# Will this change to a Trainium2 kernel pass its check?

The kernel runs 3 model parts in a row (electra, cnx2, lstm) on the 8 cores of one Trainium2 chip. It is written with Tile and Bass and kept as a source tree under src/, which a build step joins into one file. The check builds it, runs it in the instruction-level simulator with the race detector on, and compares the outputs with a reference. The source before the change passes.

## The change

~~~diff
--- a/src/cnx2/ffn.py
+++ b/src/cnx2/ffn.py
@@ -8,10 +8,10 @@
 def up(env, s, b):
     nc, a, pe, act, dve, pool = env.nc, env.arena, s.pe, s.act, s.dve, s.pool
     s.need(nc.tensor, f"c_wup{b}")
-    for k in range(KT):
+    for k in range(KT if b == 0 else 0):
         heat(env, s.take((k // 2, k % 2)), 1)
     ps = [s.take(bank)[:, PAD:PAD + POS] for bank in UP]
-    heat(env, a.banks[3][:, 0, :], 4)
+    heat(env, a.banks[3][:, 0, :], 0 if b == 0 else 3)
     hall = [a[f"c_hall{h}"][:].rearrange("p r (k t) -> p r k t", k=HK) for h in range(2)]
     def part(m, h):
         for i in range(HK):
--- a/src/common/heat.py
+++ b/src/common/heat.py
@@ -1,5 +1,5 @@
 def heat(env, bank, n):
-    nc, a = env.nc, env.arena
+    nc, a, mm = env.nc, env.arena, None
     for _ in range(n):
         mm = nc.tensor.matmul(bank, lhsT=a["ones"][:], rhs=a["heat"][:], start=True, stop=True)
     return mm
--- a/src/electra/rows.py
+++ b/src/electra/rows.py
@@ -7,7 +7,7 @@
 from src.electra.config import D, EPS, HEADS, KEEP
 Act = mybir.ActivationFunctionType
 HALF = D // 2
-def between(env, s):
+def between(env, s, loads):
     nc, a, vec, x1, pool = env.nc, env.arena, env.arena["e_vec"], env.arena["e_x1"], s.pool
     columns.turn(env, s, "e_stage", 16, (0, 1), "col_a")
     edge_masks(env, s)
@@ -15,6 +15,7 @@
     s.note("e_x1", (pool, pool(nc.gpsimd.tensor_tensor(out=x1[:], in0=a["e_res"][:], in1=vec[:, 0, :], op=Op.add))))
     pool(nc.gpsimd.tensor_tensor(out=a["e_bias"][:], in0=vec[:, 2, :], in1=vec[:, 3, :], op=Op.add))
     s.done(pool, pool.n, "e_res", "e_bias")
+    env.stream.issue_pool(s, loads)
     prepare.cols(env, s, 0, (0, 1))
     prepare.diagonals(env, s, 0, 0, 3)
 def normalize(env, s, parts, residual):
--- a/src/lstm/layer.py
+++ b/src/lstm/layer.py
@@ -1,12 +1,13 @@
+from src.common.heat import heat
 from src.lstm import prepare, rows
-from src.lstm.config import GROUP, STEPS
+from src.lstm.config import GROUP, SLOTS, STEPS
 from src.lstm.post import Post
 from src.lstm.recur import Recurrence
 PLAN = {
-    4: ["0.project"], 5: ["0.share_x", "0.stats"], 6: ["0.turn"], 8: ["1.project"], 9: ["1.share_x", "1.stats"], 10: ["1.turn"], 11: ["0.up"],
+    4: ["0.project"], 5: ["0.share_x", "0.stats"], 6: ["0.turn"], 7: ["0.up"], 8: ["0.down", "1.project"], 9: ["0.share_parts", "1.share_x", "1.stats"],
+    10: ["0.total", "1.turn"], 11: ["0.share_out", "1.up"],
 }
-TAIL = ["2.project", "0.down", "2.share_x", "0.share_parts", "1.up", "2.stats", "2.turn", "1.down", "1.share_parts", "2.up", "0.total", "2.down", "2.share_parts",
-        "0.share_out", "1.total", "1.share_out", "2.total", "2.share_out"]
+TAIL = ["2.project", "2.share_x", "1.down", "1.share_parts", "2.stats", "2.turn", "2.up", "1.total", "2.down", "2.share_parts", "1.share_out", "2.total", "2.share_out"]
 SENDS = ("share_x", "share_parts", "share_out")
 def run(env, s):
     posts, rec = [Post(env, s, g) for g in range(3)], Recurrence(env, s)
@@ -43,8 +44,12 @@
     rec.cell(i)
     if i + 1 < STEPS:
         rec.bias(i + 1)
-        rec.gates_x(i + 1)
+        rec.gates_x(i + 1, range(0, 8))
     rec.share(i)
+    if i + 1 < STEPS:
+        rec.gates_x(i + 1, range(8, SLOTS))
+    if i < 4 or i in (5, 9):
+        heat(env, s.take((3, 0)), 4)
     for name in names:
         if name.split(".")[1] not in SENDS:
             stage(posts, name)
@@ -52,8 +57,8 @@
         rows.turn(env, s, i)
     if i in (1, 2, 7):
         posts[{1: 0, 2: 1, 7: 2}[i]].residual()
-    if i == 3:
+    if i == 1:
         prepare.mlp_bias(env, s)
-    if i in (3, 5, 7):
-        prepare.mlp_gain(env, s, range(2 * (i - 3), 2 * (i - 1)))
+    if i in (2, 3, 4, 5, 6, 7):
+        prepare.mlp_gain(env, s, range(2 * (i - 2), 2 * (i - 1)))
 
--- a/src/lstm/loads.py
+++ b/src/lstm/loads.py
@@ -12,8 +12,8 @@
 def w_in(env):
     src = env.ins["lstm_w_in"].rearrange("(k p) (g u) -> p k g u", p=128, g=4)[:, :, :, bass.ds(env.pid["sp"] * UNITS, UNITS)]
     return [Load("l_win", env.arena["l_win"][:, 6 * h:6 * h + 6, g, :], src[:, 6 * h:6 * h + 6, g, :]) for g in range(4) for h in range(2)]
-def w_back(env):
-    src = env.ins["lstm_w_back"].rearrange("(r s q) (g u) -> s g r q u", r=8, s=SLOTS, q=16, g=4)[:, :, :, :, bass.ds(env.pid["sp"] * UNITS, UNITS)]
+def w_back(env, queue="sp"):
+    src = env.ins["lstm_w_back"].rearrange("(r s q) (g u) -> s g r q u", r=8, s=SLOTS, q=16, g=4)[:, :, :, :, bass.ds(env.pid[queue] * UNITS, UNITS)]
     return [Load("l_wback", env.arena["l_wback"][:, s, g, :], src[s, g]) for s in range(SLOTS) for g in range(4)]
 def mlp_small(env):
     a, ins = env.arena, env.ins
--- a/src/lstm/recur.py
+++ b/src/lstm/recur.py
@@ -13,23 +13,23 @@
         return self.env.arena.banks[0][:, i % 2, 0:G]
     def gates(self, i, lhs, w, slots, start=False, stop=False):
         ps = self.bank(i)
-        for c in range(slots):
+        for c in slots:
             for j in range(CT):
                 mm = self.env.nc.tensor.matmul(ps[BATCH * j:BATCH * j + BATCH, :].rearrange("p (g v) -> p g v", g=4), lhsT=lhs(c),
-                                               rhs=w(c)[:, :, V * j:V * j + V], start=start and c == 0, stop=stop and c == slots - 1)
+                                               rhs=w(c)[:, :, V * j:V * j + V], start=start and c == 0, stop=stop and c == SLOTS - 1)
         return mm
     def bias(self, i):
         a = self.env.arena
         self.s.take((0, i % 2))
-        return self.gates(i, lambda c: a["part"][:], lambda c: a["l_bin"][:], 1, start=True)
-    def gates_x(self, i, stop=False):
+        return self.gates(i, lambda c: a["part"][:], lambda c: a["l_bin"][:], [0], start=True)
+    def gates_x(self, i, slots=range(SLOTS), stop=False):
         a = self.env.arena
-        return self.gates(i, lambda c: a["y1t"][:, c % 6, BATCH * i:BATCH * i + BATCH], lambda c: a["l_win"][:, c, :, :], SLOTS, stop=stop)
+        return self.gates(i, lambda c: a["y1t"][:, c % 6, BATCH * i:BATCH * i + BATCH], lambda c: a["l_win"][:, c, :, :], slots, stop=stop)
     def gates_h(self, i, stop=True):
         a, nc = self.env.arena, self.env.nc
         if i in self.arrived:
             self.mails[(i - 1) % 2].arrived.hold(nc.tensor, self.arrived[i])
-        mm = self.gates(i, lambda c: a["l_hT"][:, i, BATCH * c:BATCH * c + BATCH], lambda c: a["l_wback"][:, weight_slot(c), :, :], SLOTS, stop=stop)
+        mm = self.gates(i, lambda c: a["l_hT"][:, i, BATCH * c:BATCH * c + BATCH], lambda c: a["l_wback"][:, weight_slot(c), :, :], range(SLOTS), stop=stop)
         self.ready = self.s.pe(mm) if stop else None
     def cell(self, i):
         env, s, nc, a = self.env, self.s, self.env.nc, self.env.arena
--- a/src/schedule.py
+++ b/src/schedule.py
@@ -28,8 +28,8 @@
     issue(s, eloads.second(env) + mixed(wide[0:5], thin[0:10]))
     qkv.run(env, s)
     attend.run(env, s)
-    rows.between(env, s)
-    issue(s, eloads.third(env) + cloads.weights(env, 0) + mixed(cloads.weights(env, 1), thin[10:16]) + mixed(wide[5:], thin[16:]) + lloads.initial(env),
+    rows.between(env, s, lloads.w_back(env, "pool")[10:28])
+    issue(s, eloads.third(env) + cloads.weights(env, 0) + mixed(cloads.weights(env, 1), thin[28:34]) + mixed(wide[5:], thin[34:]) + lloads.initial(env),
           gate=s.board["e_mixR"][0])
     marks = rows.mix_out(env, s)
     hid = ffn.up(env, s, marks)
~~~

## Review

The diff adds a call env.stream.issue_pool in src/electra/rows.py and reorders PLAN and TAIL in src/lstm/layer.py. Where are issue_pool, mlp_gain, mlp_bias, w_back, l_wback, l_win and the heat function defined and used in src/?

~~~text
$ grep -rnE 'issue_pool|mlp_gain|mlp_bias|w_back|l_wback|l_win|heat\(|mlp_small|lloads\.' src
src/electra/rows.py:36:    heat(env, s.take((0, 0)), 8)
src/electra/leave.py:10:    heat(env, s.take((1, 0)), 5)
src/electra/ffn.py:15:    heat(env, s.take((1, 0)), 5)
src/electra/attend.py:43:        heat(env, ps, 2)
src/electra/qkv.py:57:    heat(env, s.take((3, 1)), 4)
src/cnx2/response.py:17:    heat(env, bank, 6)
src/cnx2/conv.py:36:    heat(env, s.take((2, 0)), 3)
src/cnx2/finish.py:23:    heat(env, s.take((3, 0)), 8)
src/cnx2/ffn.py:12:        heat(env, s.take((k // 2, k % 2)), 1)
src/cnx2/ffn.py:14:    heat(env, a.banks[3][:, 0, :], 4)
src/schedule.py:26:    env.stream.issue_pool(s, eloads.rows(env), columns.loads(env, "e_stage", eloads.vectors(env)), cloads.small(env, 0), cloads.small(env, 1), lloads.state(env))
src/schedule.py:27:    wide, thin = lloads.w_in(env), lloads.w_back(env)
src/schedule.py:32:    issue(s, eloads.third(env) + cloads.weights(env, 0) + mixed(cloads.weights(env, 1), thin[10:16]) + mixed(wide[5:], thin[16:]) + lloads.initial(env),
src/schedule.py:40:    return lloads.mlp_small(env) + lloads.mlp(env)
src/common/stream.py:20:    def issue_pool(self, s, *groups):
src/common/constants.py:19:    heat(env, s.take((0, 1)), 9)
src/common/heat.py:1:def heat(env, bank, n):
src/lstm/recur.py:27:        return self.gates(i, lambda c: a["y1t"][:, c % 6, BATCH * i:BATCH * i + BATCH], lambda c: a["l_win"][:, c, :, :], SLOTS, stop=stop)
src/lstm/recur.py:32:        mm = self.gates(i, lambda c: a["l_hT"][:, i, BATCH * c:BATCH * c + BATCH], lambda c: a["l_wback"][:, weight_slot(c), :, :], SLOTS, stop=stop)
src/lstm/recur.py:64:        s.done(s.pe, s.pe.n, "l_hT", "l_wback", "l_win", "y1t", "l_bin", "part", "l_h")
src/lstm/layer.py:28:        env.stream.hold(nc.tensor, "l_bin", "l_win", "l_wback")
src/lstm/layer.py:56:        prepare.mlp_bias(env, s)
src/lstm/layer.py:58:        prepare.mlp_gain(env, s, range(2 * (i - 3), 2 * (i - 1)))
src/lstm/plan.py:3:RECUR = [("l_win", (128, SLOTS, 4, UNITS), BF16), ("l_wback", (128, SLOTS, 4, UNITS), BF16)]
src/lstm/prepare.py:23:def mlp_bias(env, s):
src/lstm/prepare.py:32:def mlp_gain(env, s, ks):
src/lstm/loads.py:14:    return [Load("l_win", env.arena["l_win"][:, 6 * h:6 * h + 6, g, :], src[:, 6 * h:6 * h + 6, g, :]) for g in range(4) for h in range(2)]
src/lstm/loads.py:15:def w_back(env):
src/lstm/loads.py:16:    src = env.ins["lstm_w_back"].rearrange("(r s q) (g u) -> s g r q u", r=8, s=SLOTS, q=16, g=4)[:, :, :, :, bass.ds(env.pid["sp"] * UNITS, UNITS)]
src/lstm/loads.py:17:    return [Load("l_wback", env.arena["l_wback"][:, s, g, :], src[s, g]) for s in range(SLOTS) for g in range(4)]
src/lstm/loads.py:18:def mlp_small(env):
~~~

The grep gave the places: mlp_bias and mlp_gain are in src/lstm/prepare.py from line 23, issue_pool at src/common/stream.py:20. Following the moved mlp_gain and mlp_bias steps of the layer.py hunk: which tiles do they read and write in src/lstm/prepare.py, and which waits guard the loads they read?

~~~text
$ cat -n src/lstm/prepare.py | sed -n '1,60p'
1	from src.common import columns, fold
2	from src.common.arena import BF16
3	from src.lstm.config import BATCH, SLOTS, V, weight_slot
4	def initial(env, s, bank):
5	    nc, a = env.nc, env.arena
6	    env.stream.hold(nc.gpsimd, "l_h0")
7	    h0 = a["l_h0p"][:].rearrange("b (s c) -> b s c", s=SLOTS)
8	    m = s.pool(nc.gpsimd.tensor_copy(out=h0.rearrange("b s (r q) -> b s r q", r=8), in_=a["l_h0"][:].rearrange("b (r s q) -> b s r q", r=8, q=16)))
9	    s.done(s.pool, m, "l_h0", "l_h0p")
10	    ps = s.take(bank).bitcast(BF16)
11	    s.pool.hold(nc.tensor, m)
12	    for c in range(SLOTS):
13	        mm = nc.tensor.transpose(ps[:, BATCH * c:BATCH * c + BATCH], h0[:, weight_slot(c), :], a["ident"][0:BATCH, 0:BATCH])
14	    m = s.pe(mm)
15	    s.pe.hold(nc.vector, m)
16	    m2 = s.dve(nc.vector.tensor_copy(out=a["l_hT"][:, 0, :], in_=ps[:, 0:SLOTS * BATCH]))
17	    s.give(bank, s.dve, m2)
18	    env.stream.hold(nc.vector, "l_c0")
19	    last = s.dve(nc.vector.tensor_copy(out=a["l_gc"][:, V:2 * V], in_=a["l_c0"][:]))
20	    s.note("l_start", (s.dve, last))
21	    s.done(s.pe, m, "l_h0p")
22	    s.done(s.dve, last, "l_c0")
23	def mlp_bias(env, s):
24	    nc, a, col = env.nc, env.arena, env.arena["l_col"]
25	    columns.turn(env, s, "l_stage", 27, (3, 1), "l_col", "l_colb")
26	    env.stream.hold(nc.tensor, "l_wmup")
27	    s.need(nc.tensor, "l_colb")
28	    m = fold.bias(env, s, a["l_wmup"], SLOTS, 3, a["l_colb"][:, 12:24], col[:, 24:27], a["l_bmup"][:], (3, 1))
29	    s.note("l_bmup", (s.dve, m))
30	    s.done(s.pe, s.pe.n, "l_colb")
31	    s.dve.hold(nc.gpsimd, m)
32	def mlp_gain(env, s, ks):
33	    m = fold.gain(env, s, env.arena["l_wmup"], env.arena["l_col"], ks, s.pool)
34	    s.note("l_wmup", (s.pool, m))
35	    s.done(s.pool, m, "l_wmup", "l_col")
~~~

prepare.py lines 32 to 35 showed mlp_gain rescaling l_wmup through fold.gain with s.pool and noting the count under l_wmup; lines 26 to 31 showed mlp_bias holding the l_wmup load. The layer.py hunk moves 0.up to step 7 and the last mlp_gain also sits at step 7. In which order does src/lstm/layer.py emit the stages and mlp_gain within one step?

~~~text
$ cat -n src/lstm/layer.py | sed -n '1,60p'
1	from src.lstm import prepare, rows
2	from src.lstm.config import GROUP, STEPS
3	from src.lstm.post import Post
4	from src.lstm.recur import Recurrence
5	PLAN = {
6	    4: ["0.project"], 5: ["0.share_x", "0.stats"], 6: ["0.turn"], 8: ["1.project"], 9: ["1.share_x", "1.stats"], 10: ["1.turn"], 11: ["0.up"],
7	}
8	TAIL = ["2.project", "0.down", "2.share_x", "0.share_parts", "1.up", "2.stats", "2.turn", "1.down", "1.share_parts", "2.up", "0.total", "2.down", "2.share_parts",
9	        "0.share_out", "1.total", "1.share_out", "2.total", "2.share_out"]
10	SENDS = ("share_x", "share_parts", "share_out")
11	def run(env, s):
12	    posts, rec = [Post(env, s, g) for g in range(3)], Recurrence(env, s)
13	    rows.gather(env, s)
14	    for i in range(STEPS):
15	        step(env, s, rec, posts, i)
16	    rec.close()
17	    rec.mails[(STEPS - 1) % 2].arrived.hold(env.nc.vector, rec.arrived[STEPS])
18	    posts[2].keep(STEPS - 1)
19	    for name in TAIL:
20	        stage(posts, name)
21	    return posts
22	def stage(posts, name):
23	    g, what = name.split(".")
24	    getattr(posts[int(g)], what)()
25	def step(env, s, rec, posts, i):
26	    nc, names = env.nc, PLAN.get(i, [])
27	    if i == 0:
28	        env.stream.hold(nc.tensor, "l_bin", "l_win", "l_wback")
29	        s.need(nc.tensor, "part", "l_start")
30	        rec.bias(0)
31	        rec.gates_h(0, stop=False)
32	        s.need(nc.tensor, "y1t_first")
33	        rec.ready = s.pe(rec.gates_x(0, stop=True))
34	        s.need(nc.tensor, "y1t")
35	    else:
36	        rec.gates_h(i)
37	        for e in (nc.vector, nc.gpsimd):
38	            rec.mails[(i - 1) % 2].arrived.hold(e, rec.arrived[i])
39	        posts[(i - 1) // GROUP].keep(i - 1)
40	    for name in names:
41	        if name.split(".")[1] in SENDS:
42	            stage(posts, name)
43	    rec.cell(i)
44	    if i + 1 < STEPS:
45	        rec.bias(i + 1)
46	        rec.gates_x(i + 1)
47	    rec.share(i)
48	    for name in names:
49	        if name.split(".")[1] not in SENDS:
50	            stage(posts, name)
51	    if i in (0, 1, 2):
52	        rows.turn(env, s, i)
53	    if i in (1, 2, 7):
54	        posts[{1: 0, 2: 1, 7: 2}[i]].residual()
55	    if i == 3:
56	        prepare.mlp_bias(env, s)
57	    if i in (3, 5, 7):
58	        prepare.mlp_gain(env, s, range(2 * (i - 3), 2 * (i - 1)))
~~~

The lines of prepare.py showed l_wmup written by mlp_gain and noted in line 34, and the diff moves 0.up to step 7. Which lines in src/ name l_wmup, and which of them read it or wait on its note?

~~~text
$ grep -rnE 'l_wmup|def up|def gain|def residual|def stage' src
src/electra/ffn.py:12:def up(env, s, marks):
src/cnx2/finish.py:11:def residual(env, s, b):
src/cnx2/ffn.py:8:def up(env, s, b):
src/common/fold.py:12:def gain(env, s, w, col, ks, line):
src/lstm/layer.py:22:def stage(posts, name):
src/lstm/plan.py:4:MLP = [("l_wmup", (128, SLOTS, MID), BF16), ("l_wmdown", (128, 3, H), BF16), ("l_wo", (128, SLOTS, UNITS), BF16)]
src/lstm/prepare.py:26:    env.stream.hold(nc.tensor, "l_wmup")
src/lstm/prepare.py:28:    m = fold.bias(env, s, a["l_wmup"], SLOTS, 3, a["l_colb"][:, 12:24], col[:, 24:27], a["l_bmup"][:], (3, 1))
src/lstm/prepare.py:33:    m = fold.gain(env, s, env.arena["l_wmup"], env.arena["l_col"], ks, s.pool)
src/lstm/prepare.py:34:    s.note("l_wmup", (s.pool, m))
src/lstm/prepare.py:35:    s.done(s.pool, m, "l_wmup", "l_col")
src/lstm/post.py:26:    def residual(self):
src/lstm/post.py:98:    def up(self, ms=range(3)):
src/lstm/post.py:101:        s.need(nc.tensor, "l_wmup")
src/lstm/post.py:106:                mm = nc.tensor.matmul(ps, lhsT=a["l_wmup"][:, k, 128 * m:128 * m + 128], rhs=a["l_nT"][:, self.g % 2, k, :], start=k == 0, stop=k == SLOTS - 1)
src/lstm/post.py:110:        s.done(s.pe, s.pe.n, "l_nT", "l_wmup")
src/lstm/loads.py:28:    out += [Load("l_wmup", a["l_wmup"][:, 3 * h:3 * h + 3, :], up[:, 3 * h:3 * h + 3, :]) for h in range(4)]
~~~

layer.py lines 48 to 58 emit the non-send stages of a step before that step's mlp_gain, so the moved 0.up at step 7 precedes the last mlp_gain there; the l_wmup grep gave post.py:101 as its need and post.py:106 as the matmul reader. What does post.up wait on and which k does it read in src/lstm/post.py?

~~~text
$ cat -n src/lstm/post.py | sed -n '60,125p'
60	        m = self.x_mail.send(self.env, self.a["l_xall"][:, self.g % 2, :, :], self.a["l_xs"][:], "repeat", "R p f -> S p R f")
61	        self.note("xall", self.x_mail.arrived, m)
62	        self.s.done(self.x_mail.arrived, m, "l_xall")
63	        self.note("x_sent", self.x_mail.sent, self.x_mail.sent.n)
64	        self.s.done(self.x_mail.sent, self.x_mail.sent.n, "l_xs")
65	    def stats(self):
66	        a, nc, s = self.a, self.nc, self.s
67	        x, mv = a["l_xall"][:, self.g % 2, :, :].rearrange("p r f -> p (r f)"), a["l_mv"][:, self.g % 2, :]
68	        self.need(nc.vector, "xall")
69	        for i in range(3):
70	            norm.row_chunk_stats(self.env, s, a["l_stats"][:], i, x[:, 512 * i:512 * i + 512])
71	        m = norm.row_scale(self.env, s, a["l_stats"][:], 3, mv, EPS, root="pool")
72	        self.note("scale", s.pool, m)
73	        s.done(s.dve, s.dve.n, "l_xall", "l_stats", "l_mv")
74	        s.done(s.pool, m, "l_mv", "half")
75	    def turn(self):
76	        a, nc, s = self.a, self.nc, self.s
77	        x, mv = a["l_xall"][:, self.g % 2, :, :].rearrange("p r f -> p (r f)"), a["l_mv"][:, self.g % 2, :]
78	        self.need(nc.vector, "scale")
79	        for h in range(2):
80	            m = norm.row_normal(self.env, s, a["l_nx"][:, 768 * h:768 * h + 768], x[:, 768 * h:768 * h + 768], mv)
81	            s.dve.hold(nc.tensor, m)
82	            ps = s.take((2, h)).bitcast(BF16)
83	            for c in range(6):
84	                mm = nc.tensor.transpose(ps[:, 128 * c:128 * c + 128], a["l_nx"][:, 768 * h + 128 * c:768 * h + 128 * c + 128], a["ident"][:])
85	            m = s.pe(mm)
86	            out, src = a["l_nT"][:, self.g % 2, 6 * h:6 * h + 6, :], ps[:, 0:768].rearrange("p (c r) -> p c r", c=6)
87	            if h == 0:
88	                s.pe.hold(nc.scalar, m)
89	                self.note("nT0_", s.act, s.act(nc.scalar.activation(out, src, Act.Copy)))
90	                s.give((2, 0), s.act, s.act.n)
91	            else:
92	                s.pe.hold(nc.vector, m)
93	                self.note("nT1_", s.dve, s.dve(nc.vector.tensor_copy(out=out, in_=src)))
94	                s.give((2, 1), s.dve, s.dve.n)
95	        s.done(s.pe, s.pe.n, "l_nx", "ident")
96	        s.done(s.act, s.act.n, "l_nT")
97	        s.done(s.dve, s.dve.n, "l_nT", "l_nx", "l_mv", "l_xall")
98	    def up(self, ms=range(3)):
99	        a, nc, s = self.a, self.nc, self.s
100	        self.need(nc.tensor, "nT0_", "nT1_")
101	        s.need(nc.tensor, "l_wmup")
102	        s.need(nc.scalar, "l_bmup")
103	        for m in ms:
104	            ps = s.take((3, 0))[:, ROWS * m:ROWS * m + ROWS]
105	            for k in range(SLOTS):
106	                mm = nc.tensor.matmul(ps, lhsT=a["l_wmup"][:, k, 128 * m:128 * m + 128], rhs=a["l_nT"][:, self.g % 2, k, :], start=k == 0, stop=k == SLOTS - 1)
107	            s.pe.hold(nc.scalar, s.pe(mm))
108	            self.note("hid", s.act, s.act(nc.scalar.activation(a["l_hid"][:, m, :], ps, Act.Relu, bias=a["l_bmup"][:, m:m + 1])))
109	            s.give((3, 0), s.act, s.act.n)
110	        s.done(s.pe, s.pe.n, "l_nT", "l_wmup")
111	        s.done(s.act, s.act.n, "l_hid", "l_bmup")
112	    def down(self, ns=range(3)):
113	        a, nc, s = self.a, self.nc, self.s
114	        self.need(nc.tensor, "hid")
115	        self.env.stream.hold(nc.tensor, "l_wmdown")
116	        for e in (nc.scalar, nc.vector):
117	            self.sent_before("p_sent", e)
118	        for n in ns:
119	            bank = ((3, 1), (2, 0), (2, 1))[n]
120	            ps = s.take(bank)
121	            for m in range(3):
122	                mm = nc.tensor.matmul(ps, lhsT=a["l_hid"][:, m, :], rhs=a["l_wmdown"][:, m, 512 * n:512 * n + 512], start=m == 0, stop=m == 2)
123	            m = s.pe(mm)
124	            out = a["l_psend"][:, 512 * n:512 * n + 512]
125	            if n == 1:
~~~

The same layer.py order leaves open which part of l_wmup the last mlp_gain rewrites; prepare.py line 33 passes ks to fold.gain, and the def grep placed that at src/common/fold.py:12. Does fold.gain write w in place for each k of ks, and does it hold its engine on any earlier reader of w?

~~~text
$ cat -n src/common/fold.py | sed -n '1,40p'
1	from concourse.alu_op_type import AluOpType as Op
2	def bias(env, s, w, kt, mt, col, b_up, out, bank):
3	    nc, ps = env.nc, s.take(bank)
4	    for m in range(mt):
5	        for k in range(kt):
6	            mm = nc.tensor.matmul(ps[:, m:m + 1], lhsT=w[:, k, 128 * m:128 * m + 128], rhs=col[:, k:k + 1], start=k == 0, stop=k == kt - 1)
7	    m = s.pe(mm)
8	    s.pe.hold(nc.vector, m)
9	    m = s.dve(nc.vector.tensor_tensor(out=out, in0=ps[:, 0:mt], in1=b_up, op=Op.add))
10	    s.give(bank, s.dve, m)
11	    return m
12	def gain(env, s, w, col, ks, line):
13	    eng = env.nc.gpsimd if line is s.pool else env.nc.vector
14	    for k in ks:
15	        m = line(eng.tensor_scalar(out=w[:, k, :], in0=w[:, k, :], scalar1=col[:, k:k + 1], scalar2=None, op0=Op.mult))
16	    return m
~~~

The post.py grep gave s.need(nc.tensor, "l_wmup") at line 101 and prepare.py line 34 notes each mlp_gain under the same name. Where are need, note, done, take, give and hold defined, and what are SLOTS, STEPS, GROUP and MID in src/?

~~~text
$ grep -rnE 'def (need|note|done|take|give|hold|issue|issue_pool|__call__)|board|SLOTS.*= |STEPS.*= |GROUP.*= |MID.*= ' src
src/electra/ffn.py:10:GROUP = 4
src/electra/ffn.py:58:            if half == 0 and k % GROUP == 0:
src/schedule.py:33:          gate=s.board["e_mixR"][0])
src/common/lines.py:5:    def __call__(self, inst):
src/common/lines.py:9:    def hold(self, engine, mark):
src/common/lines.py:13:        self.env, self.done_at, self.board, self.credit = env, done, {}, {}
src/common/lines.py:15:    def done(self, line, mark, *names):
src/common/lines.py:22:    def note(self, name, *marks):
src/common/lines.py:23:        self.board[name] = marks
src/common/lines.py:24:    def need(self, engine, *names):
src/common/lines.py:26:            for line, mark in self.board[name]:
src/common/lines.py:32:    def give(self, bank, line, mark):
src/common/lines.py:34:    def take(self, bank):
src/common/stream.py:10:    def issue(self, s, loads, queue=None, gate=None):
src/common/stream.py:20:    def issue_pool(self, s, *groups):
src/common/stream.py:30:    def hold(self, engine, *names, first=None):
src/lstm/config.py:1:STEPS, BATCH, H = 12, 32, 1536
src/lstm/config.py:3:SLOTS = 12
src/lstm/config.py:4:MID = 384
src/lstm/config.py:5:GROUP = 4
src/lstm/post.py:12:    def note(self, key, line, m):
src/lstm/post.py:14:    def need(self, engine, *keys):
src/build.py:175:    def needs(a, b, seen):  # whether loading a needs b loaded first
~~~

fold.py lines 14 to 15 rewrite w[:, k, :] in place with no hold, post.py lines 105 to 106 read each k below SLOTS, 12 by config.py:3, and line 101 needs l_wmup, whose note lines.py:23 overwrites. Hazards: l_wmup slots 10 and 11 lose their order; the issue_pool call may block gpsimd; bank (3, 0) is taken more. What do need, done, give and take wait on in src/common/lines.py?

~~~text
$ cat -n src/common/lines.py | sed -n '1,45p'
1	from contextlib import contextmanager
2	class Line:
3	    def __init__(self, tc, name, step=1, fresh=False):
4	        self.sem, self.step, self.n, self.name = tc.alloc_semaphore(name, fresh=fresh), step, 0, name
5	    def __call__(self, inst):
6	        inst.then_inc(self.sem, self.step)
7	        self.n += self.step
8	        return self.n
9	    def hold(self, engine, mark):
10	        engine.wait_ge(self.sem, mark)
11	class Section:
12	    def __init__(self, env, done):
13	        self.env, self.done_at, self.board, self.credit = env, done, {}, {}
14	        self.pe, self.act, self.dve, self.pool = env.lines
15	    def done(self, line, mark, *names):
16	        whole = [self.env.arena[n][:] if isinstance(n, str) else self.env.arena.pair_of(n) for n in names]
17	        self.done_at.setdefault((line.sem, mark), []).extend(whole)
18	    def close_lines(self):
19	        for line in (*self.env.lines, *self.env.transfers):
20	            if line.n:
21	                self.done_at.setdefault((line.sem, line.n), [])
22	    def note(self, name, *marks):
23	        self.board[name] = marks
24	    def need(self, engine, *names):
25	        for name in names:
26	            for line, mark in self.board[name]:
27	                line.hold(engine, mark)
28	    def meet(self, *engines):
29	        for engine in engines:
30	            for line in self.env.lines:
31	                line.hold(engine, line.n)
32	    def give(self, bank, line, mark):
33	        self.credit[bank] = (line, mark)
34	    def take(self, bank):
35	        if bank in self.credit:
36	            line, mark = self.credit.pop(bank)
37	            line.hold(self.env.nc.tensor, mark)
38	        return self.env.arena.banks[bank[0]][:, bank[1], :]
39	@contextmanager
40	def section(env, name):
41	    done = {}
42	    with env.tc.tile_critical(name=name, done=done):
43	        sec = Section(env, done)
44	        yield sec
45	        sec.close_lines()
~~~

lines.py answered: need waits on the marks last noted on the board, done only records end marks, take waits on the last give of a bank, and section line 42 wraps it in tile_critical. Layer.py line 54 puts residual for step 7 between 0.up and mlp_gain. Do residual or keep in src/lstm/post.py make gpsimd wait on a tensor or scalar mark that 0.up sets?

~~~text
$ cat -n src/lstm/post.py | sed -n '1,59p'
1	from concourse import bass, mybir
2	from concourse.alu_op_type import AluOpType as Op
3	from src.common import norm
4	from src.common.arena import BF16
5	from src.common.exchange import Mail
6	from src.lstm.config import BATCH, EPS, H, ROWS, SLOTS, UNITS, weight_slot
7	Act = mybir.ActivationFunctionType
8	class Post:
9	    def __init__(self, env, s, g):
10	        self.env, self.s, self.g, self.a, self.nc = env, s, g, env.arena, env.nc
11	        self.x_mail, self.p_mail, self.o_mail = (Mail(env, f"l_{n}{g}") for n in ("x", "p", "o"))
12	    def note(self, key, line, m):
13	        self.s.note(f"{key}{self.g}", (line, m))
14	    def need(self, engine, *keys):
15	        self.s.need(engine, *(f"{key}{self.g}" for key in keys))
16	    def sent_before(self, key, engine):
17	        if self.g:
18	            self.s.need(engine, f"{key}{self.g - 1}")
19	    def keep(self, step):
20	        a, i = self.a, step % 4
21	        if i == 0 and self.g:
22	            self.s.need(self.nc.vector, f"l_tr_read{self.g - 1}")
23	        src = a["l_hT"][:, step + 1, :].rearrange("p (c b) -> p c b", b=BATCH)
24	        self.note("kept", self.s.dve, self.s.dve(self.nc.vector.tensor_copy(out=a["l_tr"][:, :, BATCH * i:BATCH * i + BATCH], in_=src)))
25	        self.s.done(self.s.dve, self.s.dve.n, "l_tr", "l_hT")
26	    def residual(self):
27	        a, g = self.a, self.g
28	        src = a["l_y1r"][:, g, bass.ds(self.env.pid["pool"] % 4 * UNITS, UNITS)]
29	        self.s.need(self.nc.gpsimd, f"l_y1r{g}")
30	        self.env.stream.hold(self.nc.gpsimd, "l_bo")
31	        if g == 2:
32	            self.s.need(self.nc.gpsimd, "x_sent0")
33	        self.note("xres", self.s.pool, self.s.pool(self.nc.gpsimd.tensor_tensor(out=a["l_xres"][:, g % 2, :], in0=src, in1=a["l_bo"][:], op=Op.add)))
34	        self.s.done(self.s.pool, self.s.pool.n, "l_y1r", "l_bo", "l_xres")
35	    def project(self):
36	        a, nc, s, g = self.a, self.nc, self.s, self.g
37	        ps, xo = s.take((2, 0))[:, 0:UNITS], a["l_xo"][:, g, :]
38	        self.need(nc.tensor, "kept")
39	        self.env.stream.hold(nc.tensor, "l_wo")
40	        for c in range(SLOTS):
41	            mm = nc.tensor.matmul(ps, lhsT=a["l_tr"][:, c, :], rhs=a["l_wo"][:, weight_slot(c), :], start=c == 0, stop=c == SLOTS - 1)
42	        m = s.pe(mm)
43	        s.pe.hold(nc.vector, m)
44	        self.note("l_tr_read", s.pe, m)
45	        self.need(nc.vector, "xres")
46	        x = s.dve(nc.vector.tensor_tensor(out=xo, in0=ps, in1=a["l_xres"][:, g % 2, :], op=Op.add))
47	        s.give((2, 0), s.dve, x)
48	        s.dve.hold(nc.gpsimd, x)
49	        self.sent_before("x_sent", nc.gpsimd)
50	        self.env.stream.hold(nc.gpsimd, "l_bmd")
51	        c = s.pool(nc.gpsimd.tensor_copy(out=a["l_xs"][:], in_=xo))
52	        self.note("xs", s.pool, c)
53	        s.pool.hold(nc.gpsimd, c)
54	        self.note("xo", s.pool, s.pool(nc.gpsimd.tensor_tensor(out=xo, in0=xo, in1=a["l_bmd"][:], op=Op.add)))
55	        s.done(s.pe, m, "l_tr", "l_wo")
56	        s.done(s.dve, x, "l_xres", "l_xo")
57	        s.done(s.pool, s.pool.n, "l_xo", "l_xs", "l_bmd")
58	    def share_x(self):
59	        self.need(self.nc.gpsimd, "xs")
~~~

Lines 26 to 34 of post.py showed residual waiting on l_y1r, the l_bo load and, for group 2, x_sent0, which line 63 notes from a send; no mark of up is among them. The diff also moves the gates_x call around rec.share. In src/lstm/recur.py, what do cell and share make gpsimd wait on before the step 7 gain?

~~~text
$ cat -n src/lstm/recur.py | sed -n '1,66p'
1	from concourse import mybir
2	from concourse.alu_op_type import AluOpType as Op
3	from src.common.arena import BF16
4	from src.common.exchange import Mail
5	from src.lstm.config import BATCH, CT, SLOTS, V, weight_slot
6	Act = mybir.ActivationFunctionType
7	G = 4 * V
8	class Recurrence:
9	    def __init__(self, env, s):
10	        self.env, self.s, self.mails = env, s, [Mail(env, f"l_h{i}") for i in range(2)]
11	        self.arrived, self.updated = {}, {}
12	    def bank(self, i):
13	        return self.env.arena.banks[0][:, i % 2, 0:G]
14	    def gates(self, i, lhs, w, slots, start=False, stop=False):
15	        ps = self.bank(i)
16	        for c in range(slots):
17	            for j in range(CT):
18	                mm = self.env.nc.tensor.matmul(ps[BATCH * j:BATCH * j + BATCH, :].rearrange("p (g v) -> p g v", g=4), lhsT=lhs(c),
19	                                               rhs=w(c)[:, :, V * j:V * j + V], start=start and c == 0, stop=stop and c == slots - 1)
20	        return mm
21	    def bias(self, i):
22	        a = self.env.arena
23	        self.s.take((0, i % 2))
24	        return self.gates(i, lambda c: a["part"][:], lambda c: a["l_bin"][:], 1, start=True)
25	    def gates_x(self, i, stop=False):
26	        a = self.env.arena
27	        return self.gates(i, lambda c: a["y1t"][:, c % 6, BATCH * i:BATCH * i + BATCH], lambda c: a["l_win"][:, c, :, :], SLOTS, stop=stop)
28	    def gates_h(self, i, stop=True):
29	        a, nc = self.env.arena, self.env.nc
30	        if i in self.arrived:
31	            self.mails[(i - 1) % 2].arrived.hold(nc.tensor, self.arrived[i])
32	        mm = self.gates(i, lambda c: a["l_hT"][:, i, BATCH * c:BATCH * c + BATCH], lambda c: a["l_wback"][:, weight_slot(c), :, :], SLOTS, stop=stop)
33	        self.ready = self.s.pe(mm) if stop else None
34	    def cell(self, i):
35	        env, s, nc, a = self.env, self.s, self.env.nc, self.env.arena
36	        ps, gc, m2 = self.bank(i), a["l_gc"], a["l_m"]
37	        iff, o = a["l_if"][:, i % 2, :], a["l_o"][:, i % 2, :]
38	        s.pe.hold(nc.scalar, self.ready)
39	        s.act(nc.scalar.activation(gc[:, 0:V], ps[:, 2 * V:3 * V], Act.Tanh))
40	        m = s.act(nc.scalar.activation(iff, ps[:, 0:2 * V], Act.Sigmoid))
41	        s.act.hold(nc.vector, m)
42	        p = s.dve(nc.vector.tensor_tensor(out=m2[:], in0=iff, in1=gc[:], op=Op.mult))
43	        s.give((0, i % 2), s.act, s.act(nc.scalar.activation(o, ps[:, 3 * V:4 * V], Act.Sigmoid)))
44	        s.dve.hold(nc.vector, p)
45	        u = s.dve(nc.vector.tensor_tensor(out=gc[:, V:2 * V], in0=m2[:, 0:V], in1=m2[:, V:2 * V], op=Op.add))
46	        s.dve.hold(nc.scalar, u)
47	        t = s.act(nc.scalar.activation(a["l_tc"][:], gc[:, V:2 * V], Act.Tanh))
48	        s.act.hold(nc.vector, t)
49	        self.updated[i] = s.dve(nc.vector.tensor_tensor(out=a["l_h"][:], in0=o, in1=a["l_tc"][:], op=Op.mult))
50	    def share(self, i):
51	        env, s, nc, a = self.env, self.s, self.env.nc, self.env.arena
52	        pt, hs, mail = s.take((1, i % 2))[0:V, :].bitcast(BF16)[:, 0:128], a["l_hs"][:, i % 2, :], self.mails[i % 2]
53	        s.dve.hold(nc.tensor, self.updated[i])
54	        m = s.pe(nc.tensor.transpose(pt, a["l_h"][:], a["ident"][:]))
55	        s.pe.hold(nc.vector, m)
56	        mail.sent.hold(nc.vector, mail.sent.n)
57	        m = s.dve(nc.vector.tensor_copy(out=hs, in_=pt))
58	        s.give((1, i % 2), s.dve, m)
59	        s.dve.hold(nc.gpsimd, m)
60	        dst = a["l_hT"][:, i + 1, :].rearrange("p (k f) -> p k f", k=3)
61	        self.arrived[i + 1] = mail.send(env, dst, hs, "repeat", "R (k q) f -> S (R q) k f", k=3, q=16)
62	    def close(self):
63	        s = self.s
64	        s.done(s.pe, s.pe.n, "l_hT", "l_wback", "l_win", "y1t", "l_bin", "part", "l_h")
65	        s.done(s.act, s.act.n, "l_if", "l_o", "l_gc", "l_tc")
66	        s.done(s.dve, s.dve.n, "l_if", "l_o", "l_gc", "l_m", "l_tc", "l_h", "l_hs")
~~~

recur.py lines 51 to 61 showed share holding gpsimd on the l_hs copy, whose tensor mark comes from the transpose at line 54, emitted ahead of 0.up; cell emits nothing on gpsimd. One other open hazard is the rows.py hunk's issue_pool of l_wback loads. In src/common/stream.py, what does issue_pool wait on, and how does hold count loads issued from two queues?

~~~text
$ cat -n src/common/stream.py | sed -n '1,60p'
1	RING = 12
2	LOADED = 16
3	class Load:
4	    def __init__(self, name, dst, src):
5	        self.name, self.dst, self.src = name, dst, src
6	class Stream:
7	    def __init__(self, env):
8	        self.env, self.at, self.own, self.here = env, 0, 0, {}
9	        self.ring = [env.tc.alloc_semaphore(f"load{i}") for i in range(RING)]
10	    def issue(self, s, loads, queue=None, gate=None):
11	        eng = queue or self.env.nc.sync
12	        if gate and loads:
13	            gate[0].hold(eng, gate[1])
14	        for load in loads:
15	            slot, turn = self.at % RING, self.at // RING
16	            self.at += 1
17	            if turn:
18	                eng.wait_ge(self.ring[slot], LOADED * turn)
19	            self.start(s, eng, load, self.ring[slot], LOADED * (turn + 1))
20	    def issue_pool(self, s, *groups):
21	        for group in groups:
22	            self.own += 1
23	            sem = self.env.tc.alloc_semaphore(f"pload{self.own}")
24	            for load in group:
25	                self.start(s, self.env.nc.gpsimd, load, sem, LOADED * len(group))
26	    def start(self, s, eng, load, sem, count):
27	        eng.dma_start(out=load.dst, in_=load.src).then_inc(sem, LOADED)
28	        self.here.setdefault(load.name, {})[sem.num] = (sem, count)
29	        s.done_at.setdefault((sem, count), []).append(self.env.arena[load.name][:])
30	    def hold(self, engine, *names, first=None):
31	        for name in names:
32	            for sem, count in [*self.here[name].values()][:first]:
33	                engine.wait_ge(sem, count)
~~~

stream.py lines 20 to 33 showed issue_pool waiting on no semaphore, using a fresh pload semaphore, and hold waiting on each semaphore recorded for a name, so two queues for l_wback are both counted. Whether the old gate guarded l_wback memory is still open. In src/schedule.py, in which section are thin loads issued, and how do the sections follow one another?

~~~text
$ cat -n src/schedule.py | sed -n '1,75p'
1	from src.cnx2 import layer as cnx2
2	from src.cnx2 import loads as cloads
3	from src.cnx2 import prepare as cprep
4	from src.common import columns, constants, exchange
5	from src.common.lines import section
6	from src.common.map import place
7	from src.electra import attend, ffn, leave, qkv, rows
8	from src.electra import loads as eloads
9	from src.lstm import layer as lstm
10	from src.lstm import loads as lloads
11	from src.lstm import prepare
12	from src.lstm import rows as lrows
13	def mixed(wide, thin):
14	    n, out = -(-len(thin) // len(wide)), []
15	    for i, load in enumerate(wide):
16	        out += [load, *thin[n * i:n * i + n]]
17	    return out
18	def electra(env, s):
19	    issue = env.stream.issue
20	    x, small = eloads.first(env)
21	    issue(s, x)
22	    issue(s, small, queue=env.nc.scalar)
23	    constants.build(env, s, 3072)
24	    exchange.hello(env, s)
25	    env.read_core_index()
26	    env.stream.issue_pool(s, eloads.rows(env), columns.loads(env, "e_stage", eloads.vectors(env)), cloads.small(env, 0), cloads.small(env, 1), lloads.state(env))
27	    wide, thin = lloads.w_in(env), lloads.w_back(env)
28	    issue(s, eloads.second(env) + mixed(wide[0:5], thin[0:10]))
29	    qkv.run(env, s)
30	    attend.run(env, s)
31	    rows.between(env, s)
32	    issue(s, eloads.third(env) + cloads.weights(env, 0) + mixed(cloads.weights(env, 1), thin[10:16]) + mixed(wide[5:], thin[16:]) + lloads.initial(env),
33	          gate=s.board["e_mixR"][0])
34	    marks = rows.mix_out(env, s)
35	    hid = ffn.up(env, s, marks)
36	    cprep.cols(env, s, 1, (2, 0))
37	    prepare.initial(env, s, (2, 1))
38	    cprep.diagonals(env, s, 0, 3, 7)
39	    leave.turn(env, s, ffn.down(env, s, hid))
40	    return lloads.mlp_small(env) + lloads.mlp(env)
41	def run(env):
42	    place(env.arena)
43	    constants.identity(env)
44	    with section(env, "main") as s:
45	        left = electra(env, s)
46	        cnx2.run(env, s, left)
47	        posts = lstm.run(env, s)
48	        banks = [b[:] for b in env.arena.banks]
49	        for line in (s.pe, s.act, s.dve):
50	            s.done(line, line.n, *banks)
51	    leave.store(env)
52	    lrows.store(env)
53	    for p in posts:
54	        p.store()
~~~

schedule.py line 44 showed one section around all three layers, and lines 28 to 33 the thin loads, the second part gated on e_mixR. What that gate protects in l_wback stays open, as placement was not read. The l_wmup hazard is decided by lines read. Does the check of the changed kernel report two unordered accesses to l_wmup?

## Verdict

1. The layer.py hunk moves 0.up from step 11 to step 7 and splits mlp_gain into pairs of slots, so step 7 still scales slots 10 and 11 (range(2 * 5, 2 * 6)).
2. layer.py lines 48 to 50 emit a step's stages before mlp_gain at lines 57 to 58. So 0.up precedes the last gain.
3. Before, 0.up at step 11 came after the step 7 gain, and s.need at post.py:101 took that gain's mark. Now need takes the step 6 mark, which covers slots 0 to 9 (lines.py:22-27).
4. post.py:105-106 read slots 0 to 11 on nc.tensor. fold.py:14-15 rewrite slots 10 and 11 in place on gpsimd, with no hold.
5. In the other direction, residual (post.py:26-34) waits on no mark of up. share (recur.py:51-61) holds gpsimd on a copy whose tensor mark precedes up. done orders nothing inside the section (lines.py:15-18, 42). Read and write are therefore unordered, and the weights could be unscaled as well.
6. issue_pool (stream.py:20-33) waits on no semaphore, and hold counts both queues' l_wback loads. The old e_mixR gate is lost for slices 10 to 27; placement of l_wback was not read, so this remains open, and would likely also be a race.
7. The earlier mlp_bias wait for l_wmup's load and the extra heat on bank (3, 0) also remain open, at lower weight. Step 5 weighs most: data race.

Forecast: data race.

## The check

~~~text
tile_stack_electra_cnx2_lstm.py: 40 modules, 1522 lines
E   concourse.bass_interp.WorkerRaceCondition: Worker process crashed during simulation: 1 (exit code 1), 2 (exit code 1), 3 (exit code 1), 4 (exit code 1), 5 (exit code 1), 6 (exit code 1), 7 (exit code 1), 8 (exit code 1)
E   Worker 1 raised bass_rust.RaceCondition: Single-core race (core 0)
E   READ(timed_kernel/l_wmup_132) without proper synchronization with prior op WRITE(timed_kernel/l_wmup_132) which is Pool instruction #103, but this READ is only synchronized with Pool instructions through #101.
E   Prior Instruction I-2991 :  PL TensorScalarPtr out=[dt.bfloat16@timed_kernel/l_wmup_132_set+3840:[[4608, 128], [1, 384]]] in=[dt.bfloat16@timed_kernel/l_wmup_132_set+3840:[[4608, 128], [1, 384]], dt.float32@timed_kernel/l_col_123_set+10:[[27, 128], [1, 1]]] op0=AluOpType.mult reverse0=False op1=AluOpType.bypass reverse1=False apply_transpose=False is_tensor_scalar_addr=False is_scalar_tensor_tensor=False is_tensor_tensor_scan=False negate_second_output=False  update:S[pool]++1 layer=timed_kernel
E   Current Instruction I-2953 :  PE Matmult out=[dt.float32@pair3_set:[[1024, 128], [1, 128]]] in=[dt.bfloat16@timed_kernel/l_nT_138_set+1280:[[3072, 128], [1, 128]], dt.bfloat16@timed_kernel/l_wmup_132_set+3840:[[4608, 128], [1, 128]]] start_tensor_calc=False stop_tensor_calc=False tile_size=(128, 128) tile_position=(0, 0)  layer=timed_kernel
E   Prior WRITE AP: PhysicalAccessPattern(ap=[[4608, 128], [1, 384]], offset=3840, dtype=dt.bfloat16, dynamic_ap_info=None, memref='timed_kernel/l_wmup_132', memsetref='timed_kernel/l_wmup_132_set', shape_register=None, bass_ap=None)
E   Current READ AP: PhysicalAccessPattern(ap=[[4608, 128], [1, 128]], offset=3840, dtype=dt.bfloat16, dynamic_ap_info=None, memref='timed_kernel/l_wmup_132', memsetref='timed_kernel/l_wmup_132_set', shape_register=None, bass_ap=None)
E   Shadow view of prior WRITE:1666
E   Shadow view of current READ:1372
E   Prior Instruction Traceback:
E     File "test_sim_stack_electra_cnx2_lstm.py", line 1161, in test_tile_stack_electra_cnx2_lstm
E       _rtest()
E     File "test_sim_stack_electra_cnx2_lstm.py", line 867, in test_tile_stack_electra_cnx2_lstm
E       _ret = tile_stack_electra_cnx2_lstm_kernel(tc, ins, outs)
E     File "src/main.py:13, in tile_stack_electra_cnx2_lstm_kernel
E       schedule__run(common_env__Env(tc, ins, outs))
E     File "src/schedule.py:47, in schedule__run
E       posts = lstm_layer__run(env, s)
E     File "src/lstm/layer.py:16, in lstm_layer__run
E       lstm_layer__step(env, s, rec, posts, i)
E     File "src/lstm/layer.py:63, in lstm_layer__step
E       lstm_prepare__mlp_gain(env, s, range(2 * (i - 2), 2 * (i - 1)))
E     File "src/lstm/prepare.py:33, in lstm_prepare__mlp_gain
E       m = common_fold__gain(env, s, env.arena["l_wmup"], env.arena["l_col"], ks, s.pool)
E     File "src/common/fold.py:15, in common_fold__gain
E       m = line(eng.tensor_scalar(out=w[:, k, :], in0=w[:, k, :], scalar1=col[:, k:k + 1], scalar2=None, op0=common_fold__Op.mult))
E   Current Instruction Traceback:
E     File "test_sim_stack_electra_cnx2_lstm.py", line 1161, in test_tile_stack_electra_cnx2_lstm
E       _rtest()
E     File "test_sim_stack_electra_cnx2_lstm.py", line 867, in test_tile_stack_electra_cnx2_lstm
E       _ret = tile_stack_electra_cnx2_lstm_kernel(tc, ins, outs)
E     File "src/main.py:13, in tile_stack_electra_cnx2_lstm_kernel
E       schedule__run(common_env__Env(tc, ins, outs))
E     File "src/schedule.py:47, in schedule__run
E       posts = lstm_layer__run(env, s)
E     File "src/lstm/layer.py:16, in lstm_layer__run
E       lstm_layer__step(env, s, rec, posts, i)
E     File "src/lstm/layer.py:55, in lstm_layer__step
E       lstm_layer__stage(posts, name)
E     File "src/lstm/layer.py:25, in lstm_layer__stage
...
E     File "src/lstm/post.py:106, in up
E       mm = nc.tensor.matmul(ps, lhsT=a["l_wmup"][:, k, 128 * m:128 * m + 128], rhs=a["l_nT"][:, self.g % 2, k, :], start=k == 0, stop=k == lstm_config__SLOTS - 1)
E   caused by RuntimeError: in instruction I-2953: OpDebugInfo(OpDebugInfoData { op_name: None, tensorizer_id: None, filename: Some("tile_stack_electra_cnx2_lstm.py"), lineno: Some(1158), bass_funcname: Some("lstm_post__Post.up"), kernel_name: Some("test_tile_stack_electra_cnx2_lstm:timed_kernel"), 
E   (The other workers' errors are in this exception's `raised`, and on stderr.)
1 failed
~~~

## Finding the cause

The output confirmed the l_wmup race: the matmul at post.py:106 is synchronized with Pool through #101, while the gain at layer.py:63 writes offset 3840, which is 10 * 384, as Pool #103. The changed PLAN and TAIL also move down, share_parts, total and share_out. In src/lstm/post.py, what guards the tiles those stages share between groups?

~~~text
$ cat -n src/lstm/post.py | sed -n '112,180p'
112	    def down(self, ns=range(3)):
113	        a, nc, s = self.a, self.nc, self.s
114	        self.need(nc.tensor, "hid")
115	        self.env.stream.hold(nc.tensor, "l_wmdown")
116	        for e in (nc.scalar, nc.vector):
117	            self.sent_before("p_sent", e)
118	        for n in ns:
119	            bank = ((3, 1), (2, 0), (2, 1))[n]
120	            ps = s.take(bank)
121	            for m in range(3):
122	                mm = nc.tensor.matmul(ps, lhsT=a["l_hid"][:, m, :], rhs=a["l_wmdown"][:, m, 512 * n:512 * n + 512], start=m == 0, stop=m == 2)
123	            m = s.pe(mm)
124	            out = a["l_psend"][:, 512 * n:512 * n + 512]
125	            if n == 1:
126	                s.pe.hold(nc.scalar, m)
127	                self.note(f"part{n}_", s.act, s.act(nc.scalar.activation(out, ps, Act.Copy)))
128	                s.give(bank, s.act, s.act.n)
129	            else:
130	                s.pe.hold(nc.vector, m)
131	                self.note(f"part{n}_", s.dve, s.dve(nc.vector.tensor_copy(out=out, in_=ps)))
132	                s.give(bank, s.dve, s.dve.n)
133	        s.done(s.pe, s.pe.n, "l_hid", "l_wmdown")
134	        s.done(s.act, s.act.n, "l_psend")
135	        s.done(s.dve, s.dve.n, "l_psend")
136	    def share_parts(self):
137	        for n in range(3):
138	            self.need(self.nc.gpsimd, f"part{n}_")
139	        m = self.p_mail.send(self.env, self.a["l_precv"][:, self.g, :, :], self.a["l_psend"][:], "rearrange", "R p (S f) -> S p R f")
140	        self.note("precv", self.p_mail.arrived, m)
141	        self.s.done(self.p_mail.arrived, m, "l_precv")
142	        self.note("p_sent", self.p_mail.sent, self.p_mail.sent.n)
143	        self.s.done(self.p_mail.sent, self.p_mail.sent.n, "l_psend")
144	    def total(self):
145	        a, nc, s, g = self.a, self.nc, self.s, self.g
146	        ps = s.take((3, 0))[:, 0:UNITS]
147	        self.need(nc.tensor, "precv")
148	        for r in range(8):
149	            mm = nc.tensor.matmul(ps, lhsT=a["ident"][:], rhs=a["l_precv"][:, g, r, :], start=r == 0, stop=r == 7)
150	        m = s.pe(mm)
151	        s.pe.hold(nc.vector, m)
152	        self.need(nc.vector, "xo")
153	        self.sent_before("o_sent", nc.vector)
154	        self.note("own", s.dve, s.dve(nc.vector.tensor_tensor(out=a["l_own"][:], in0=ps, in1=a["l_xo"][:, g, :], op=Op.add)))
155	        s.give((3, 0), s.dve, s.dve.n)
156	        s.done(s.pe, m, "l_precv", "ident")
157	        s.done(s.dve, s.dve.n, "l_own", "l_xo")
158	    def share_out(self):
159	        self.need(self.nc.gpsimd, "own")
160	        m = self.o_mail.send(self.env, self.a["l_out"][:, self.g, :, :], self.a["l_own"][:], "repeat", "R p f -> S p R f")
161	        self.s.done(self.o_mail.arrived, m, "l_out")
162	        self.note("o_sent", self.o_mail.sent, self.o_mail.sent.n)
163	        self.s.done(self.o_mail.sent, self.o_mail.sent.n, "l_own")
164	    def store(self):
165	        g, out = self.g, self.a["l_out"]
166	        self.nc.sync.dma_start(out=self.env.outs[2][ROWS * g:ROWS * g + ROWS, :], in_=out[:, g, :, :].rearrange("p r f -> p (r f)"))
~~~

post.py lines 112 to 163 showed the shared l_psend, l_own and bank guards keeping the need order in the new PLAN and TAIL. The moved share_parts and share_out now write l_precv and l_out during the recurrence. Where does src/ name l_precv, l_out, l_psend, l_own, l_hid and the weights l_wback and l_win, and where is place defined?

~~~text
$ grep -rnE 'l_precv|l_out|l_psend|l_own|l_hid|"l_wback|"l_win|def place' src
src/common/map.py:5:def place(a):
src/lstm/recur.py:27:        return self.gates(i, lambda c: a["y1t"][:, c % 6, BATCH * i:BATCH * i + BATCH], lambda c: a["l_win"][:, c, :, :], slots, stop=stop)
src/lstm/recur.py:32:        mm = self.gates(i, lambda c: a["l_hT"][:, i, BATCH * c:BATCH * c + BATCH], lambda c: a["l_wback"][:, weight_slot(c), :, :], range(SLOTS), stop=stop)
src/lstm/recur.py:64:        s.done(s.pe, s.pe.n, "l_hT", "l_wback", "l_win", "y1t", "l_bin", "part", "l_h")
src/lstm/layer.py:29:        env.stream.hold(nc.tensor, "l_bin", "l_win", "l_wback")
src/lstm/plan.py:3:RECUR = [("l_win", (128, SLOTS, 4, UNITS), BF16), ("l_wback", (128, SLOTS, 4, UNITS), BF16)]
src/lstm/plan.py:20:    ("l_hid", (128, 3, ROWS), BF16), ("l_psend", (128, H), BF16), ("l_precv", (128, 3, 8, UNITS), BF16),
src/lstm/plan.py:21:    ("l_own", (128, UNITS), BF16), ("l_out", (128, 3, 8, UNITS), BF16),
src/lstm/post.py:108:            self.note("hid", s.act, s.act(nc.scalar.activation(a["l_hid"][:, m, :], ps, Act.Relu, bias=a["l_bmup"][:, m:m + 1])))
src/lstm/post.py:111:        s.done(s.act, s.act.n, "l_hid", "l_bmup")
src/lstm/post.py:122:                mm = nc.tensor.matmul(ps, lhsT=a["l_hid"][:, m, :], rhs=a["l_wmdown"][:, m, 512 * n:512 * n + 512], start=m == 0, stop=m == 2)
src/lstm/post.py:124:            out = a["l_psend"][:, 512 * n:512 * n + 512]
src/lstm/post.py:133:        s.done(s.pe, s.pe.n, "l_hid", "l_wmdown")
src/lstm/post.py:134:        s.done(s.act, s.act.n, "l_psend")
src/lstm/post.py:135:        s.done(s.dve, s.dve.n, "l_psend")
src/lstm/post.py:139:        m = self.p_mail.send(self.env, self.a["l_precv"][:, self.g, :, :], self.a["l_psend"][:], "rearrange", "R p (S f) -> S p R f")
src/lstm/post.py:141:        self.s.done(self.p_mail.arrived, m, "l_precv")
src/lstm/post.py:143:        self.s.done(self.p_mail.sent, self.p_mail.sent.n, "l_psend")
src/lstm/post.py:149:            mm = nc.tensor.matmul(ps, lhsT=a["ident"][:], rhs=a["l_precv"][:, g, r, :], start=r == 0, stop=r == 7)
src/lstm/post.py:154:        self.note("own", s.dve, s.dve(nc.vector.tensor_tensor(out=a["l_own"][:], in0=ps, in1=a["l_xo"][:, g, :], op=Op.add)))
src/lstm/post.py:156:        s.done(s.pe, m, "l_precv", "ident")
src/lstm/post.py:157:        s.done(s.dve, s.dve.n, "l_own", "l_xo")
src/lstm/post.py:160:        m = self.o_mail.send(self.env, self.a["l_out"][:, self.g, :, :], self.a["l_own"][:], "repeat", "R p f -> S p R f")
src/lstm/post.py:161:        self.s.done(self.o_mail.arrived, m, "l_out")
src/lstm/post.py:163:        self.s.done(self.o_mail.sent, self.o_mail.sent.n, "l_own")
src/lstm/post.py:165:        g, out = self.g, self.a["l_out"]
src/lstm/loads.py:14:    return [Load("l_win", env.arena["l_win"][:, 6 * h:6 * h + 6, g, :], src[:, 6 * h:6 * h + 6, g, :]) for g in range(4) for h in range(2)]
src/lstm/loads.py:17:    return [Load("l_wback", env.arena["l_wback"][:, s, g, :], src[s, g]) for s in range(SLOTS) for g in range(4)]
src/build.py:181:    def place(name):
~~~

The grep listed l_precv and l_out in src/lstm/plan.py lines 20 to 21, without addresses, and pointed to place in src/common/map.py:5. Do the lines of that function put l_wback, l_win, l_precv, l_out or l_wmup in bytes that other tiles also occupy?

~~~text
$ cat -n src/common/map.py | sed -n '1,60p'
1	from src.cnx2 import plan as cnx2
2	from src.common import constants
3	from src.electra import plan as electra
4	from src.lstm import plan as lstm
5	def place(a):
6	    small = a.stack(0, constants.PLAN + cnx2.CONSTS + cnx2.SHARED + lstm.CONSTS)
7	    weights = a.stack(small, electra.WEIGHTS)
8	    assert a.stack(small, lstm.MLP + lstm.POST_ROWS) <= weights
9	    kept = a.stack(weights, electra.KEPT + cnx2.MAIL + cnx2.KEPT)
10	    state = a.stack(kept, lstm.STATE)
11	    bridge = a.stack(state, electra.CONSTS + electra.BRIDGE)
12	    work = max(a.stack(bridge, electra.FRONT), a.stack(bridge, electra.BACK), a.stack(state, cnx2.WORK))
13	    cweights = a.stack(work, cnx2.WEIGHTS)
14	    assert a.stack(work, lstm.POST) <= cweights
15	    end = a.stack(cweights, lstm.RECUR)
16	    print("arena:", a.base, small, weights, kept, state, bridge, work, cweights, end)
~~~

map.py lines 7 to 15 place l_wback and l_win after cweights, the top of the arena, apart from the other stacks, and the l_precv and l_out group over the cnx2 weights; the lost e_mixR gate guarded no shared l_wback bytes. What remains is the step of the last mlp_gain. Does starting the pairs at step 1, right after mlp_bias, order them ahead of 0.up?

The race detector names l_wmup: the PE matmul at post.py:106 reads offset 3840, slot 10 (10 * 384), synchronized with Pool through #101, while Pool #103, fold.py:15 from layer.py:63, writes that slot. The change moved 0.up to step 7 in PLAN and spread mlp_gain over steps 2 to 7, two slots each. A step emits its stages before its gain, so s.need at post.py:101 takes the mark of step 6, which covers slots 0 to 9. The residual of step 7 is #102, and the gain of slots 10 and 11 is emitted after the read without an order. The old plan had 0.up at step 11, after the gain of step 7.

~~~diff
--- a/src/lstm/layer.py
+++ b/src/lstm/layer.py
@@ -59,6 +59,6 @@
         posts[{1: 0, 2: 1, 7: 2}[i]].residual()
     if i == 1:
         prepare.mlp_bias(env, s)
-    if i in (2, 3, 4, 5, 6, 7):
-        prepare.mlp_gain(env, s, range(2 * (i - 2), 2 * (i - 1)))
+    if i in (1, 2, 3, 4, 5, 6):
+        prepare.mlp_gain(env, s, range(2 * (i - 1), 2 * i))
 
~~~

The kernel likely passes. The gain of slots 10 and 11 falls in step 6, so the need of 0.up in step 7 takes a mark that covers all 12 slots. The first pair, in step 1, follows mlp_bias, whose line 31 already holds gpsimd until the unscaled weights have been read.

~~~text
tile_stack_electra_cnx2_lstm.py: 40 modules, 1522 lines
Relative error of output 0 in the simulator: 4.167e-03
Relative error of output 1 in the simulator: 5.174e-03
Relative error of output 2 in the simulator: 6.087e-03
1 passed
~~~

## Why

In src/lstm/layer.py the change put 0.up in step 7, while the last mlp_gain, for slots 10 and 11 of l_wmup, was also in step 7. A step emits its stages before its gain, so the need at post.py:101 took the mark noted in step 6, which covers slots 0 to 9. The matmul at post.py:106 reads all twelve slots, and fold.py:15 rewrites slots 10 and 11 in place on gpsimd. The check raised RaceCondition: the read of slot 10 was synchronized with Pool through #101, but the write was #103. Moving all six gain pairs one step earlier, with 0.up left in step 7, passed.

In these runs, the check passed where the last gain of l_wmup was emitted in a step before 0.up, and failed where it was emitted after 0.up in the same step.

Read before the verdict: src/lstm/prepare.py:1-60, src/lstm/layer.py:1-60, src/lstm/post.py:60-125, src/common/fold.py:1-40, src/common/lines.py:1-45, src/lstm/post.py:1-59, src/lstm/recur.py:1-66, src/common/stream.py:1-60, src/schedule.py:1-75.
